# Will this change to a Trainium2 kernel pass its check?

The kernel runs 3 model parts in a row (electra, cnx2, lstm) on the 8 cores of one Trainium2 chip. It is written with Tile and Bass and kept as a source tree under src/, which a build step joins into one file. The check builds it, runs it in the instruction-level simulator with the race detector on, and compares the outputs with a reference. The source before the change passes.

## The change

~~~diff
--- a/src/cnx2/layer.py
+++ b/src/cnx2/layer.py
@@ -2,7 +2,7 @@
 from src.common.exchange import Mail
 from src.common.pe import spin
 def run(env, s, loads):
-    h_mail, y_mail = ([Mail(env, f"c_{n}{h}", renew=h == 0) for h in range(2)] for n in "hy")
+    h_mail, y_mail = ([Mail(env, f"c_{n}{h}", renew=h == 1) for h in range(2)] for n in "hy")
     z_mail = Mail(env, "c_z", renew=True)
     def load(mail):
         env.stream.issue(s, loads.pop(0), gate=(mail.sent, mail.sent.n))
@@ -16,7 +16,7 @@
         prepare.fold_up(env, s, b)
         if b == 0:
             prepare.diagonals(env, s, 1, 2, 5)
-        load(h_mail[0])
+        load(h_mail[1])
         spin(env, s, (1, 0), 3)
         s.need(env.nc.tensor, f"c_wup{b}")
         spin(env, s, (1, 0), 2)
@@ -30,10 +30,8 @@
             prepare.diagonals(env, s, 1, 5, 7)
         response.scale(env, s)
         ffn.down(env, s, b, y_mail)
-        load(y_mail[0])
-        spin(env, s, (3, 1), 2)
-        y_mail[0].sent.hold(env.nc.tensor, y_mail[0].sent.n)
-        spin(env, s, (3, 1), 2)
+        load(y_mail[1])
+        spin(env, s, (3, 1), 3)
         finish.add(env, s, b == 1)
     for h in range(2):
         s.need(env.nc.gpsimd, f"c_y1{h}")
--- a/src/common/views.py
+++ b/src/common/views.py
@@ -5,8 +5,6 @@
     return bass.AP(ap.tensor, ap.offset + start * step, [part, [stride * step, count], [step, width]])
 def spread(ap, count):
     return bass.AP(ap.tensor, ap.offset, [*map(list, ap.ap), [0, count]])
-def same(ap, count):
-    return bass.AP(ap.tensor, ap.offset, [list(ap.ap[0]), [0, count]])
 def repeat(ap, count):
     dims = [list(d) for d in ap.ap]
     return bass.AP(ap.tensor, ap.offset, [dims[0], [0, count], *dims[1:]])
--- a/src/lstm/layer.py
+++ b/src/lstm/layer.py
@@ -9,15 +9,16 @@
 from src.lstm.recur import Recurrence
 Act = mybir.ActivationFunctionType
 PLAN = {
-    4: ["0.project"], 5: ["0.flip", "0.share_x"], 6: ["0.scale", "0.up"], 7: ["0.turn", "0.down0"], 8: ["0.down12", "0.share_parts", "1.project"],
-    9: ["1.flip", "1.share_x", "0.total"], 10: ["0.share_out", "1.scale", "1.up"], 11: ["1.turn", "1.down0", "2.project"],
+    4: ["0.project"], 5: ["0.flip", "0.share_x"], 6: ["0.scale"], 7: ["0.up"], 8: ["0.turn", "0.down0", "1.project"],
+    9: ["1.flip", "1.share_x", "0.down12"], 10: ["0.share_parts", "1.scale", "1.up"], 11: ["2.project", "1.turn"],
 }
-TAIL = ["3.project", "2.flip", "2.share_x", "3.flip", "3.share_x", "1.down12", "1.share_parts", "sqrt", "2.scale", "2.up", "3.scale", "3.up",
+TAIL = ["2.flip", "2.share_x", "3.project", "3.flip", "3.share_x", "0.total", "1.down", "0.share_out", "1.share_parts", "sqrt", "2.scale", "2.up",
+        "3.scale", "3.up",
         "2.turn", "3.turn", "2.down", "2.share_parts", "3.down", "3.share_parts", "1.total", "1.share_out", "2.total", "2.share_out",
         "3.total", "3.share_out"]
 RESIDUAL = {1: 0, 2: 1, 7: 2, 9: 3}
-STORES = {4: "l_y1r", 6: "e_y0all", 11: "l_out0"}
-SPINS = {0: 2, 1: 2, 2: 2, 5: 2, 7: 1, 9: 1}
+STORES = {7: "l_y1r", 8: "e_y0all"}
+SPINS = {0: 2, 1: 2, 2: 2, 3: 1}
 def run(env, s, loads):
     mails = {n: Mail(env, f"l_{n}") for n in ("x0", "x1", "p0", "p1", "p3", "o0", "o1", "o2", "o3")}
     posts = [Post(env, s, g, steps, mails[f"x{g % 2}"], mails[("p0", "p1", "p0", "p3")[g]], mails[f"o{g}"], g == 3) for g, steps in enumerate(TILES)]
@@ -27,17 +28,18 @@
     for i in range(STEPS):
         step(env, s, rec, posts, i, y0)
         if loads:
-            env.stream.issue(s, loads.pop(0), gate=(s.dve, rec.copied))
+            env.stream.issue(s, loads.pop(0), gate=(rec.mails[i % 2].sent, rec.mails[i % 2].sent.n))
         if i in STORES:
             s.done(s.dve, rec.copied, STORES[i])
     assert not loads
     rec.close()
-    rec.mails[(STEPS - 1) % 2].arrived.hold(env.nc.tensor, rec.arrived[STEPS])
     for name in TAIL:
         if name == "sqrt":
             tables.warm(env, s, Act.Sqrt)
-        else:
-            stage(posts, name)
+            continue
+        if name == "3.project":
+            rec.mails[(STEPS - 1) % 2].arrived.hold(env.nc.tensor, rec.arrived[STEPS])
+        stage(posts, name)
     return posts
 def stage(posts, name):
     g, what = name.split(".")
@@ -59,8 +61,6 @@
         for e in (nc.vector, nc.gpsimd):
             rec.mails[(i - 1) % 2].arrived.hold(e, rec.arrived[i])
         next(p for p in posts if i - 1 in p.steps).keep(i - 1)
-    if i == 6:
-        prepare.mlp_gain(env, s, range(9, 12))
     rec.cell(i)
     if i + 1 < STEPS:
         rec.bias(i + 1)
@@ -73,14 +73,14 @@
     if i == 3:
         prepare.mlp_columns(env, s)
         prepare.mlp_bias(env, s)
-        prepare.mlp_mean(env, s, range(0, 6))
-    if i == 4:
-        prepare.mlp_mean(env, s, range(6, 12))
     for name in PLAN.get(i, []):
         stage(posts, name)
     if i in (4, 5):
-        prepare.mlp_gain(env, s, range(3) if i == 4 else range(3, 9))
-    spin(env, s, (3, 1), SPINS.get(i, 0))
+        prepare.mlp_gain(env, s, range(5) if i == 4 else range(5, 12))
+    if i == 6:
+        prepare.mlp_sums(env, s, range(12), (2, 0))
+    if i in SPINS:
+        spin(env, s, (1, (i + 1) % 2), SPINS[i])
     if i < 3:
         rows.turn(env, s, i)
     if i in RESIDUAL:
--- a/src/lstm/plan.py
+++ b/src/lstm/plan.py
@@ -12,7 +12,7 @@
     ("l_h", (128, V), BF16), ("l_hs", (V, 2, 128), BF16),
 ]
 POST_ROWS = [
-    ("l_staged", (27, 128), BF16), ("l_y1r", (128, 3, 768), BF16), ("l_tr", (128, SLOTS, ROWS), BF16), ("l_X", (128, 2, SLOTS, ROWS), BF16), ("l_z", (128, 2, MID), BF16), ("l_mean", (128, MID), F32),
+    ("l_staged", (27, 128), BF16), ("l_y1r", (128, 3, 768), BF16), ("l_tr", (128, SLOTS, ROWS), BF16), ("l_X", (128, 2, SLOTS, ROWS), BF16), ("l_z", (128, 2, MID), BF16), ("l_sums", (128, MID), F32), ("l_zf", (128, MID), F32),
     ("l_hid", (128, 2, 3, ROWS), BF16), ("l_xT", (UNITS // 2, 2, 2, ROWS), BF16), ("l_xs", (128, 2, UNITS), BF16),
 ]
 POST = [
--- a/src/lstm/post.py
+++ b/src/lstm/post.py
@@ -5,7 +5,7 @@
 from src.lstm.config import BATCH, EPS, MID, SLOTS, UNITS, weight_slot
 Act = mybir.ActivationFunctionType
 HALF = UNITS // 2
-RINGS = {"project": (2, 0), "flip": (2, 1), "up": (3, 0), "turn": (2, 1), "down": ((3, 1), (2, 0), (2, 1)), "total": (3, 0)}
+RINGS = {"project": (3, 1), "flip": (2, 1), "up": (3, 0), "turn": (2, 1), "down": ((3, 0), (2, 0), (2, 1)), "total": (3, 1)}
 LAST = {"project": (0, 0), "flip": (0, 1), "up": (1, 0), "turn": (1, 1), "down": ((0, 0), (0, 1), (1, 0)), "total": (1, 1)}
 class Post:
     def __init__(self, env, s, g, steps, x_mail, p_mail, o_mail, last):
@@ -56,42 +56,49 @@
         self.note("kept_read", (s.pe, m))
         s.pe.hold(nc.vector, m)
         self.need(nc.vector, "xres")
-        x = s.dve(nc.vector.tensor_tensor(out=xo, in0=ps, in1=a["l_xres"][0:r, self.ring, :], op=Op.add))
-        s.give(self.banks["project"], s.dve, x)
-        self.note("xo_made", (s.dve, x))
-        s.dve.hold(nc.scalar, x)
-        s.dve.hold(nc.vector, x)
+        self.before("flipped", nc.vector, 2)
         self.before("x_sent", nc.vector, 2)
-        self.before("flipped", nc.scalar, 2)
-        c = s.act(nc.scalar.activation(a["l_xs"][0:r, self.ring, :], xo, Act.Copy))
-        self.note("xs", (s.act, c))
+        x = [s.dve(nc.vector.tensor_tensor(out=out, in0=ps, in1=a["l_xres"][0:r, self.ring, :], op=Op.add)) for out in (a["l_xs"][0:r, self.ring, :], xo)]
+        s.give(self.banks["project"], s.dve, x[1])
+        self.note("xs", (s.dve, x[0]))
+        self.note("xo_made", (s.dve, x[1]))
+        s.dve.hold(nc.vector, x[1])
         st = s.dve(nc.vector.bn_stats(out=a["l_st"][0:r, self.ring, :], in_=xo))
-        self.note("st", (s.dve, st), (s.act, c))
+        self.note("st", (s.dve, st))
         s.done(s.pe, m, "l_hT", "l_tr", "l_wo")
-        s.done(s.act, c, "l_xs", "l_xo")
-        s.done(s.dve, st, "l_xres", "l_xo", "l_st")
+        s.done(s.dve, st, "l_xres", "l_xo", "l_st", "l_xs")
     def flip(self):
-        a, nc, s, r = self.a, self.nc, self.s, self.r
-        ps, xs = s.take(self.banks["flip"]), a["l_xs"][0:r, self.ring, :]
+        a, nc, s, r, n = self.a, self.nc, self.s, self.r, 2 if self.r > BATCH else 4
+        ps, xs, w = s.take(self.banks["flip"]), a["l_xs"][0:r, self.ring, :], UNITS // n
         self.need(nc.tensor, "xs")
-        for h in range(2):
-            mm = transpose(self.env, ps[0:HALF, r * h:r * h + r], xs[:, HALF * h:HALF * h + HALF], a["ident"][0:r, 0:r])
+        for h in range(n):
+            mm = transpose(self.env, ps[0:w, r * h:r * h + r], xs[:, w * h:w * h + w], a["ident"][0:r, 0:r])
         m = s.pe(mm)
         self.note("flipped", (s.pe, m))
-        s.pe.hold(nc.vector, m)
-        self.before("x_sent", nc.vector, 2)
-        c = s.dve(nc.vector.tensor_copy(out=a["l_xT"][:, self.ring, :, 0:r], in_=ps[0:HALF, 0:2 * r].rearrange("p (h r) -> p h r", h=2)))
-        s.give(self.banks["flip"], s.dve, c)
-        self.note("xT", (s.dve, c))
+        s.pe.hold(nc.scalar, m)
+        self.before("x_sent", nc.scalar, 2)
+        out = a["l_xT"][0:w, self.ring, :, :].rearrange("p h r -> p (h r)")[:, 0:n * r]
+        c = s.act(nc.scalar.activation(out, ps[0:w, 0:n * r], Act.Copy))
+        s.give(self.banks["flip"], s.act, c)
+        self.note("xT", (s.act, c))
         s.done(s.pe, m, "l_xs", "ident")
-        s.done(s.dve, c, "l_xT")
+        s.done(s.act, c, "l_xT")
+    def X(self):
+        x = self.a["l_X"][:, self.ring, :, :].rearrange("p s r -> p (s r)")
+        if self.r == BATCH:
+            return x[:, 0:SLOTS * BATCH].rearrange("p (k f) -> p k f", k=3)
+        return x[:, 0:SLOTS * self.r].rearrange("p (s r) -> p s r", s=SLOTS)
     def share_x(self):
         a, env, nc, mail, r, i = self.a, self.env, self.nc, self.x_mail, self.r, self.ring
         self.need(nc.gpsimd, "st")
         self.need(nc.gpsimd, "xT")
         mail.send(env, a["l_stall"][0:r, i, :, :], a["l_st"][0:r, i, :], "repeat", "R p f -> S p R f")
-        for h in range(2):
-            m = mail.send(env, a["l_X"][:, i, 6 * h:6 * h + 6, 0:r], a["l_xT"][:, i, h, 0:r], "repeat", "R (k q) f -> S (q R) k f", k=6, q=16)
+        x, xT = self.X(), a["l_xT"][:, i, :, :].rearrange("p h r -> p (h r)")
+        if r == BATCH:
+            m = mail.send(env, x, xT[0:UNITS // 4, 0:4 * r], "repeat", "R (k q) f -> S (q R) k f", k=3, q=16)
+        else:
+            for h in range(2):
+                m = mail.send(env, x[:, 6 * h:6 * h + 6, :], xT[:, r * h:r * h + r], "repeat", "R (k q) f -> S (q R) k f", k=6, q=16)
         self.note("x", (mail.arrived, m))
         self.note("x_sent", (mail.sent, mail.sent.n))
         env.stream.hold(nc.gpsimd, "l_bmd")
@@ -113,17 +120,23 @@
         ps = s.take(self.banks["up"])[0:r, 0:MID]
         self.need(nc.tensor, "x")
         s.need(nc.tensor, "l_wmup")
+        x = self.X()
         for k in range(SLOTS):
-            mm = nc.tensor.matmul(ps, lhsT=a["l_X"][:, i, k, 0:r], rhs=a["l_wmup"][:, k, :], start=k == 0, stop=k == SLOTS - 1)
+            lhs, w = (x[:, k // 4, BATCH * (k % 4):BATCH * (k % 4) + BATCH], weight_slot(k)) if r == BATCH else (x[:, k, :], k)
+            mm = nc.tensor.matmul(ps, lhsT=lhs, rhs=a["l_wmup"][:, w, :], start=k == 0, stop=k == SLOTS - 1)
         m = s.pe(mm)
         s.pe.hold(nc.vector, m)
         self.need(nc.vector, "scale")
+        s.need(nc.vector, "l_sums")
         self.before("turned", nc.vector, 2)
-        z = s.dve(nc.vector.tensor_scalar_mul(a["l_z"][0:r, i, :], ps, a["l_mv"][0:r, i, 2:3]))
-        s.give(self.banks["up"], s.dve, z)
+        z, mv = a["l_zf"][0:r, :], a["l_mv"][0:r, i, :]
+        m2 = s.dve(nc.vector.scalar_tensor_tensor(out=z, in0=a["l_sums"][0:r, :], scalar=mv[:, 0:1], in1=ps, op0=Op.mult, op1=Op.add))
+        s.give(self.banks["up"], s.dve, m2)
+        s.dve.hold(nc.vector, m2)
+        z = s.dve(nc.vector.tensor_scalar_mul(a["l_z"][0:r, i, :], z, mv[:, 2:3]))
         self.note("z", (s.dve, z))
         s.done(s.pe, m, "l_X", "l_wmup")
-        s.done(s.dve, z, "l_z", "l_mv")
+        s.done(s.dve, z, "l_z", "l_zf", "l_mv", "l_sums")
     def turn(self):
         a, nc, s, r, i = self.a, self.nc, self.s, self.r, self.ring
         ps = s.take(self.banks["turn"])[:, 0:3 * r].rearrange("p (m r) -> p m r", m=3)
@@ -137,13 +150,12 @@
         self.before("hid_read", nc.scalar, 2)
         for m in range(3):
             h = s.act(nc.scalar.activation(a["l_hid"][:, i, m, 0:r], ps[:, m, :], Act.Relu, bias=a["l_bmup"][:, m:m + 1]))
+            self.note(f"hid{m}_", (s.act, h))
         s.give(self.banks["turn"], s.act, h)
-        self.note("hid", (s.act, h))
         s.done(s.pe, mark, "l_z", "ident")
         s.done(s.act, h, "l_hid", "l_bmup")
     def down(self, ns=range(3)):
         a, nc, s, r, i = self.a, self.nc, self.s, self.r, self.ring
-        self.need(nc.tensor, "hid")
         self.env.stream.hold(nc.tensor, "l_wmdown")
         for e in (nc.scalar, nc.vector):
             self.before("p_sent", e, 2)
@@ -151,6 +163,7 @@
             bank = self.banks["down"][n]
             ps = s.take(bank)[0:r, :]
             for m in range(3):
+                self.need(nc.tensor, f"hid{m}_")
                 mm = nc.tensor.matmul(ps, lhsT=a["l_hid"][:, i, m, 0:r], rhs=a["l_wmdown"][:, m, 512 * n:512 * n + 512], start=m == 0, stop=m == 2)
             m = s.pe(mm)
             out = a["l_psend"][0:r, i, 512 * n:512 * n + 512]
--- a/src/lstm/prepare.py
+++ b/src/lstm/prepare.py
@@ -1,8 +1,9 @@
+from concourse import mybir
 from concourse.alu_op_type import AluOpType as Op
 from src.common import columns, fold
 from src.common.arena import BF16
-from src.common.views import same
-from src.lstm.config import BATCH, H, MID, SLOTS, V, weight_slot
+from src.lstm.config import BATCH, MID, SLOTS, V, weight_slot
+Act = mybir.ActivationFunctionType
 def initial(env, s, bank):
     nc, a = env.nc, env.arena
     env.stream.hold(nc.gpsimd, "l_h0")
@@ -37,23 +38,27 @@
     env.stream.hold(nc.tensor, "l_wmup")
     s.need(nc.tensor, "l_colb")
     m = fold.bias(env, s, a["l_wmup"], SLOTS, 3, colb[:, 12:24], col[:, 24:27], a["l_bmup"][:], (3, 1))
-    s.note("l_bmup", (s.dve, m))
-def mlp_mean(env, s, ks):
-    nc, a, colb = env.nc, env.arena, env.arena["l_colb"]
-    ps = (s.take((3, 0)) if ks[0] == 0 else a.banks[3][:, 0, :])[:, 0:MID]
+    s.note("l_bmup", (s.dve, m), (s.pe, s.pe.n))
+    s.done(s.pe, s.pe.n, "l_colb")
+def mlp_gain(env, s, ks):
+    a = env.arena
+    s.need(env.nc.scalar, "l_bmup", "l_colb")
     for k in ks:
-        mm = nc.tensor.matmul(ps, lhsT=same(colb[:, k:k + 1], 128), rhs=a["l_wmup"][:, k, :], start=k == 0, stop=k == SLOTS - 1)
+        w = a["l_wmup"][:, k, :]
+        m = s.act(env.nc.scalar.activation(w, w, Act.Copy, scale=a["l_col"][:, k:k + 1]))
+    s.note("l_wmup", (s.act, m))
+    s.done(s.act, m, "l_wmup", "l_col")
+def mlp_sums(env, s, ks, bank):
+    nc, a = env.nc, env.arena
+    ps = (s.take(bank) if ks[0] == 0 else a.banks[bank[0]][:, bank[1], :])[:, 0:MID]
+    s.need(nc.tensor, "l_wmup")
+    for k in ks:
+        mm = nc.tensor.matmul(ps, lhsT=a["ones"][:], rhs=a["l_wmup"][:, k, :], start=k == 0, stop=k == SLOTS - 1)
     if ks[-1] == SLOTS - 1:
         s.pe.hold(nc.vector, s.pe(mm))
-        m = s.dve(nc.vector.tensor_scalar(out=a["l_mean"][:], in0=ps, scalar1=1.0 / H, scalar2=None, op0=Op.mult))
-        s.give((3, 0), s.dve, m)
-        s.dve.hold(nc.vector, m)
-        s.done(s.pe, s.pe.n, "l_colb")
-def mlp_gain(env, s, ks):
-    a, nc = env.arena, env.nc
-    for k in ks:
-        w = a["l_wmup"][:, k, :]
-        m = s.dve(nc.vector.scalar_tensor_tensor(out=w, in0=w, scalar=a["l_col"][:, k:k + 1], in1=a["l_mean"][:], op0=Op.mult, op1=Op.subtract))
-    s.note("l_wmup", (s.dve, m))
-    s.done(s.dve, m, "l_wmup", "l_col", "l_mean")
+        m = s.dve(nc.vector.tensor_scalar(out=a["l_sums"][:], in0=ps, scalar1=-1.0, scalar2=None, op0=Op.mult))
+        s.give(bank, s.dve, m)
+        s.note("l_sums", (s.dve, m))
+        s.done(s.pe, s.pe.n, "ones", "l_wmup")
+        s.done(s.dve, m, "l_sums")
 
--- a/src/lstm/recur.py
+++ b/src/lstm/recur.py
@@ -7,7 +7,7 @@
 G = 4 * V
 class Recurrence:
     def __init__(self, env, s):
-        self.env, self.s, self.mails = env, s, [Mail(env, f"l_h{i}") for i in range(2)]
+        self.env, self.s, self.mails = env, s, [Mail(env, f"l_h{i}", renew=True) for i in range(2)]
         self.arrived, self.updated = {}, {}
     def bank(self, i):
         return self.env.arena.banks[0][:, i % 2, 0:G]
--- a/src/schedule.py
+++ b/src/schedule.py
@@ -31,8 +31,8 @@
                     lambda i: ((lloads.state(env), cloads.small(env, 1)), (thin("pool", 18, 32),))[i])
         w_in, mlp = lloads.w_in(env), lloads.mlp(env)
         wo, up, md = mlp[0:8], mlp[8:16], mlp[16:19]
-        pauses = [w0[1:] + w1[0:1], w1[1:] + w_in[0:2], w_in[2:6], w_in[6:8] + wo[0:4], wo[4:8] + up[0:4], up[4:8] + lloads.mlp_small(env),
-                  md[0:1], md[1:2], md[2:3]]
+        pauses = [w0[1:] + wo[0:3], w1[0:1] + w_in[0:2], w1[1:] + w_in[2:4], w_in[4:6] + wo[3:5], w_in[6:8] + wo[5:8], [],
+                  lloads.mlp_small(env) + up[0:3], up[3:6], up[6:8], md[0:1], md[1:2], md[2:3]]
         cnx2.run(env, s, pauses)
         posts = lstm.run(env, s, pauses)
         banks = [b[:] for b in env.arena.banks]
~~~

## Review

The diff flips renew in src/cnx2/layer.py and adds renew=True to the mails in src/lstm/recur.py. What does Mail do with renew, and which lines define it, read it or build a Mail across the source?

~~~text
$ grep -rnE 'renew|Mail\(|class Mail|\.sent\b' src
src/electra/leave.py:32:        self.env, self.mail = env, Mail(env, "e_y0")
src/electra/attend.py:13:    mail = Mail(env, "e_mix")
src/electra/attend.py:88:    s.note("e_mix_sent", (mail.sent, mail.sent.n))
src/cnx2/layer.py:5:    h_mail, y_mail = ([Mail(env, f"c_{n}{h}", renew=h == 0) for h in range(2)] for n in "hy")
src/cnx2/layer.py:6:    z_mail = Mail(env, "c_z", renew=True)
src/cnx2/layer.py:8:        env.stream.issue(s, loads.pop(0), gate=(mail.sent, mail.sent.n))
src/cnx2/layer.py:35:        y_mail[0].sent.hold(env.nc.tensor, y_mail[0].sent.n)
src/cnx2/ffn.py:49:        mail[0].sent.hold(e, mail[0].sent.n)
src/cnx2/ffn.py:50:        mail[1].sent.hold(e, mail[1].sent.n)
src/common/exchange.py:3:class Mail:
src/common/exchange.py:4:    def __init__(self, env, name, renew=False):
src/common/exchange.py:5:        self.name, self.renew, self.outs = name, renew, []
src/common/exchange.py:10:        self.sent = Line(env.tc, f"{self.name}_out{len(self.outs) or ''}", env.nc.gpsimd.remote_dma_broadcast_local_sem_inc)
src/common/exchange.py:11:        self.outs.append(self.sent)
src/common/exchange.py:12:        env.transfers.append(self.sent)
src/common/exchange.py:14:        if self.renew and self.sent.n:
src/common/exchange.py:16:        env.nc.gpsimd.remote_dma_broadcast_einops(dst, src, self.arrived.sem, self.sent.sem, sizes=sizes or None, **{kind: pattern})
src/common/exchange.py:18:        self.sent.n += self.sent.step
src/common/exchange.py:25:    a, mail = env.arena, Mail(env, "hello")
src/lstm/recur.py:10:        self.env, self.s, self.mails = env, s, [Mail(env, f"l_h{i}") for i in range(2)]
src/lstm/recur.py:56:        mail.sent.hold(nc.vector, mail.sent.n)
src/lstm/layer.py:22:    mails = {n: Mail(env, f"l_{n}") for n in ("x0", "x1", "p0", "p1", "p3", "o0", "o1", "o2", "o3")}
src/lstm/post.py:96:        self.note("x_sent", (mail.sent, mail.sent.n))
src/lstm/post.py:180:        self.note("p_sent", (self.p_mail.sent, self.p_mail.sent.n))
src/lstm/post.py:181:        self.s.done(self.p_mail.sent, self.p_mail.sent.n, "l_psend")
src/lstm/post.py:201:        self.note("o_sent", (self.o_mail.sent, self.o_mail.sent.n))
src/lstm/post.py:202:        self.s.done(self.o_mail.sent, self.o_mail.sent.n, "l_own")
~~~

The grep showed that renew is read at src/common/exchange.py lines 5 and 14, and that sent is a Line built at line 10. How do send and the arrival count work there, and what guards a change of the sent semaphore?

~~~text
$ cat -n src/common/exchange.py | sed -n '1,50p'
1	from src.common.lines import Line
2	ARRIVED = 16
3	class Mail:
4	    def __init__(self, env, name, renew=False):
5	        self.name, self.renew, self.outs = name, renew, []
6	        self.arrived = Line(env.tc, f"{name}_in", ARRIVED, fresh=True)
7	        env.transfers.append(self.arrived)
8	        self.own(env)
9	    def own(self, env):
10	        self.sent = Line(env.tc, f"{self.name}_out{len(self.outs) or ''}", env.nc.gpsimd.remote_dma_broadcast_local_sem_inc)
11	        self.outs.append(self.sent)
12	        env.transfers.append(self.sent)
13	    def send(self, env, dst, src, kind, pattern, **sizes):
14	        if self.renew and self.sent.n:
15	            self.own(env)
16	        env.nc.gpsimd.remote_dma_broadcast_einops(dst, src, self.arrived.sem, self.sent.sem, sizes=sizes or None, **{kind: pattern})
17	        self.arrived.n += ARRIVED
18	        self.sent.n += self.sent.step
19	        return self.arrived.n
20	    def close(self, s, dst, src):
21	        s.done(self.arrived, self.arrived.n, *dst)
22	        for sent in self.outs:
23	            s.done(sent, sent.n, *src)
24	def hello(env, s):
25	    a, mail = env.arena, Mail(env, "hello")
26	    s.need(env.nc.gpsimd, "half")
27	    mail.send(env, a["hello"][:].rearrange("p (r f) -> p r f", f=1), a["half"][0:1, 0:1], "repeat", "R p f -> S p R f")
28	    mail.close(s, ["hello"], ["half"])
~~~

Line 14 showed that a renewing mail takes a new sent Line at each later send, while arrived stays one Line. The PLAN and TAIL hunks of src/lstm/layer.py reorder share_parts, total and share_out: what do they wait on?

~~~text
$ cat -n src/lstm/post.py | sed -n '143,222p'
143	        s.done(s.act, h, "l_hid", "l_bmup")
144	    def down(self, ns=range(3)):
145	        a, nc, s, r, i = self.a, self.nc, self.s, self.r, self.ring
146	        self.need(nc.tensor, "hid")
147	        self.env.stream.hold(nc.tensor, "l_wmdown")
148	        for e in (nc.scalar, nc.vector):
149	            self.before("p_sent", e, 2)
150	        for n in ns:
151	            bank = self.banks["down"][n]
152	            ps = s.take(bank)[0:r, :]
153	            for m in range(3):
154	                mm = nc.tensor.matmul(ps, lhsT=a["l_hid"][:, i, m, 0:r], rhs=a["l_wmdown"][:, m, 512 * n:512 * n + 512], start=m == 0, stop=m == 2)
155	            m = s.pe(mm)
156	            out = a["l_psend"][0:r, i, 512 * n:512 * n + 512]
157	            if n == 1:
158	                s.pe.hold(nc.scalar, m)
159	                mark = (s.act, s.act(nc.scalar.activation(out, ps, Act.Copy)))
160	            else:
161	                s.pe.hold(nc.vector, m)
162	                mark = (s.dve, s.dve(nc.vector.tensor_copy(out=out, in_=ps)))
163	            self.note(f"part{n}_", mark)
164	            s.give(bank, *mark)
165	        self.note("hid_read", (s.pe, m))
166	        s.done(s.pe, s.pe.n, "l_hid", "l_wmdown")
167	        s.done(s.act, s.act.n, "l_psend")
168	        s.done(s.dve, s.dve.n, "l_psend")
169	    def down0(self):
170	        self.down([0])
171	    def down12(self):
172	        self.down([1, 2])
173	    def share_parts(self):
174	        r = self.r
175	        for n in range(3):
176	            self.need(self.nc.gpsimd, f"part{n}_")
177	        m = self.p_mail.send(self.env, self.a["l_precv"][0:r, self.g, :, :], self.a["l_psend"][0:r, self.ring, :], "rearrange", "R p (S f) -> S p R f")
178	        self.note("precv", (self.p_mail.arrived, m))
179	        self.s.done(self.p_mail.arrived, m, "l_precv")
180	        self.note("p_sent", (self.p_mail.sent, self.p_mail.sent.n))
181	        self.s.done(self.p_mail.sent, self.p_mail.sent.n, "l_psend")
182	    def total(self):
183	        a, nc, s, g, r = self.a, self.nc, self.s, self.g, self.r
184	        ps = s.take(self.banks["total"])[0:r, 0:UNITS]
185	        self.need(nc.tensor, "precv")
186	        for k in range(8):
187	            mm = nc.tensor.matmul(ps, lhsT=a["ident"][0:r, 0:r], rhs=a["l_precv"][0:r, g, k, :], start=k == 0, stop=k == 7)
188	        m = s.pe(mm)
189	        s.pe.hold(nc.vector, m)
190	        self.need(nc.vector, "xo")
191	        self.before("o_sent", nc.vector, 2)
192	        self.note("own", (s.dve, s.dve(nc.vector.tensor_tensor(out=a["l_own"][0:r, self.ring, :], in0=ps, in1=a["l_xo"][0:r, g, :], op=Op.add))))
193	        s.give(self.banks["total"], s.dve, s.dve.n)
194	        s.done(s.pe, m, "l_precv", "ident")
195	        s.done(s.dve, s.dve.n, "l_own", "l_xo")
196	    def share_out(self):
197	        r = self.r
198	        self.need(self.nc.gpsimd, "own")
199	        m = self.o_mail.send(self.env, self.a[f"l_out{self.g}"][0:r, :, :], self.a["l_own"][0:r, self.ring, :], "repeat", "R p f -> S p R f")
200	        self.s.done(self.o_mail.arrived, m, f"l_out{self.g}")
201	        self.note("o_sent", (self.o_mail.sent, self.o_mail.sent.n))
202	        self.s.done(self.o_mail.sent, self.o_mail.sent.n, "l_own")
203	    def store(self):
204	        row = BATCH * self.steps[0]
205	        self.nc.sync.dma_start(out=self.env.outs[2][row:row + self.r, :], in_=self.a[f"l_out{self.g}"][0:self.r, :, :].rearrange("p r f -> p (r f)"))
~~~

The diff changes parts of the first half of src/lstm/post.py, where Post, need, note, before and the rings are set. Which bank does each step take, what does before(name, engine, 2) wait on, and which slots do two posts share?

~~~text
$ cat -n src/lstm/post.py | sed -n '1,80p'
1	from concourse import bass, mybir
2	from concourse.alu_op_type import AluOpType as Op
3	from src.common import norm
4	from src.common.pe import transpose
5	from src.lstm.config import BATCH, EPS, MID, SLOTS, UNITS, weight_slot
6	Act = mybir.ActivationFunctionType
7	HALF = UNITS // 2
8	RINGS = {"project": (2, 0), "flip": (2, 1), "up": (3, 0), "turn": (2, 1), "down": ((3, 1), (2, 0), (2, 1)), "total": (3, 0)}
9	LAST = {"project": (0, 0), "flip": (0, 1), "up": (1, 0), "turn": (1, 1), "down": ((0, 0), (0, 1), (1, 0)), "total": (1, 1)}
10	class Post:
11	    def __init__(self, env, s, g, steps, x_mail, p_mail, o_mail, last):
12	        self.env, self.s, self.g, self.a, self.nc, self.steps, self.last = env, s, g, env.arena, env.nc, steps, last
13	        self.r, self.ring, self.banks = BATCH * len(steps), g % 2, LAST if last else RINGS
14	        self.x_mail, self.p_mail, self.o_mail = x_mail, p_mail, o_mail
15	    def note(self, key, *marks):
16	        self.s.note(f"{key}{self.g}", *marks)
17	    def need(self, engine, *keys):
18	        self.s.need(engine, *(f"{key}{self.g}" for key in keys))
19	    def before(self, key, engine, n=1):
20	        if self.g >= n:
21	            self.s.need(engine, f"{key}{self.g - n}")
22	    def residual(self):
23	        a, g, r, row = self.a, self.g, self.r, BATCH * self.steps[0]
24	        rows = slice(row % 128, row % 128 + r)
25	        src = a["l_y1r"][rows, row // 128, bass.ds(self.env.pid["pool"] % 4 * UNITS, UNITS)]
26	        self.s.need(self.nc.gpsimd, f"l_y1r{row // 128}")
27	        self.env.stream.hold(self.nc.gpsimd, "l_bo")
28	        self.before("xo_made", self.nc.gpsimd, 2)
29	        if rows.start:
30	            self.s.pool.hold(self.nc.gpsimd, self.s.pool.n)
31	        self.note("xres", (self.s.pool, self.s.pool(self.nc.gpsimd.tensor_tensor(out=a["l_xres"][0:r, self.ring, :], in0=src, in1=a["l_bo"][rows, :], op=Op.add))))
32	        if rows.start:
33	            self.s.pool.hold(self.nc.gpsimd, self.s.pool.n)
34	        self.s.done(self.s.pool, self.s.pool.n, "l_bo", "l_xres")
35	    def keep(self, step):
36	        a, s, k = self.a, self.s, BATCH * self.steps.index(step)
37	        if self.r == BATCH:
38	            return
39	        if k == 0:
40	            self.before("kept_read", self.nc.vector)
41	        m = s.dve(self.nc.vector.tensor_copy(out=a["l_tr"][:, :, k:k + BATCH], in_=a["l_hT"][:, step + 1, :].rearrange("p (c b) -> p c b", b=BATCH)))
42	        self.note("kept", (s.dve, m))
43	        s.done(s.dve, m, "l_tr", "l_hT")
44	    def project(self):
45	        a, nc, s, g, r = self.a, self.nc, self.s, self.g, self.r
46	        ps, xo = s.take(self.banks["project"])[0:r, 0:UNITS], a["l_xo"][0:r, g, :]
47	        if r == BATCH:
48	            h = lambda c: a["l_hT"][:, self.steps[0] + 1, BATCH * c:BATCH * c + BATCH]
49	        else:
50	            self.need(nc.tensor, "kept")
51	            h = lambda c: a["l_tr"][:, c, 0:r]
52	        self.env.stream.hold(nc.tensor, "l_wo")
53	        for c in range(SLOTS):
54	            mm = nc.tensor.matmul(ps, lhsT=h(c), rhs=a["l_wo"][:, weight_slot(c), :], start=c == 0, stop=c == SLOTS - 1)
55	        m = s.pe(mm)
56	        self.note("kept_read", (s.pe, m))
57	        s.pe.hold(nc.vector, m)
58	        self.need(nc.vector, "xres")
59	        x = s.dve(nc.vector.tensor_tensor(out=xo, in0=ps, in1=a["l_xres"][0:r, self.ring, :], op=Op.add))
60	        s.give(self.banks["project"], s.dve, x)
61	        self.note("xo_made", (s.dve, x))
62	        s.dve.hold(nc.scalar, x)
63	        s.dve.hold(nc.vector, x)
64	        self.before("x_sent", nc.vector, 2)
65	        self.before("flipped", nc.scalar, 2)
66	        c = s.act(nc.scalar.activation(a["l_xs"][0:r, self.ring, :], xo, Act.Copy))
67	        self.note("xs", (s.act, c))
68	        st = s.dve(nc.vector.bn_stats(out=a["l_st"][0:r, self.ring, :], in_=xo))
69	        self.note("st", (s.dve, st), (s.act, c))
70	        s.done(s.pe, m, "l_hT", "l_tr", "l_wo")
71	        s.done(s.act, c, "l_xs", "l_xo")
72	        s.done(s.dve, st, "l_xres", "l_xo", "l_st")
73	    def flip(self):
74	        a, nc, s, r = self.a, self.nc, self.s, self.r
75	        ps, xs = s.take(self.banks["flip"]), a["l_xs"][0:r, self.ring, :]
76	        self.need(nc.tensor, "xs")
77	        for h in range(2):
78	            mm = transpose(self.env, ps[0:HALF, r * h:r * h + r], xs[:, HALF * h:HALF * h + HALF], a["ident"][0:r, 0:r])
79	        m = s.pe(mm)
80	        self.note("flipped", (s.pe, m))
~~~

Lines 177 and 185 showed that share_parts counts on p_mail.arrived and total waits on that count; sent guards l_psend. Does src/lstm/layer.py share the p0 mail between posts 0 and 2, and what stands between 0.total and 2.share_parts in each order?

~~~text
$ cat -n src/lstm/layer.py | sed -n '9,88p'
9	from src.lstm.recur import Recurrence
10	Act = mybir.ActivationFunctionType
11	PLAN = {
12	    4: ["0.project"], 5: ["0.flip", "0.share_x"], 6: ["0.scale", "0.up"], 7: ["0.turn", "0.down0"], 8: ["0.down12", "0.share_parts", "1.project"],
13	    9: ["1.flip", "1.share_x", "0.total"], 10: ["0.share_out", "1.scale", "1.up"], 11: ["1.turn", "1.down0", "2.project"],
14	}
15	TAIL = ["3.project", "2.flip", "2.share_x", "3.flip", "3.share_x", "1.down12", "1.share_parts", "sqrt", "2.scale", "2.up", "3.scale", "3.up",
16	        "2.turn", "3.turn", "2.down", "2.share_parts", "3.down", "3.share_parts", "1.total", "1.share_out", "2.total", "2.share_out",
17	        "3.total", "3.share_out"]
18	RESIDUAL = {1: 0, 2: 1, 7: 2, 9: 3}
19	STORES = {4: "l_y1r", 6: "e_y0all", 11: "l_out0"}
20	SPINS = {0: 2, 1: 2, 2: 2, 5: 2, 7: 1, 9: 1}
21	def run(env, s, loads):
22	    mails = {n: Mail(env, f"l_{n}") for n in ("x0", "x1", "p0", "p1", "p3", "o0", "o1", "o2", "o3")}
23	    posts = [Post(env, s, g, steps, mails[f"x{g % 2}"], mails[("p0", "p1", "p0", "p3")[g]], mails[f"o{g}"], g == 3) for g, steps in enumerate(TILES)]
24	    rec, y0 = Recurrence(env, s), leave.Share(env)
25	    tables.warm(env, s, Act.Sigmoid)
26	    rows.gather(env, s)
27	    for i in range(STEPS):
28	        step(env, s, rec, posts, i, y0)
29	        if loads:
30	            env.stream.issue(s, loads.pop(0), gate=(s.dve, rec.copied))
31	        if i in STORES:
32	            s.done(s.dve, rec.copied, STORES[i])
33	    assert not loads
34	    rec.close()
35	    rec.mails[(STEPS - 1) % 2].arrived.hold(env.nc.tensor, rec.arrived[STEPS])
36	    for name in TAIL:
37	        if name == "sqrt":
38	            tables.warm(env, s, Act.Sqrt)
39	        else:
40	            stage(posts, name)
41	    return posts
42	def stage(posts, name):
43	    g, what = name.split(".")
44	    getattr(posts[int(g)], what)()
45	def step(env, s, rec, posts, i, y0):
46	    nc = env.nc
47	    if i == 0:
48	        env.stream.hold(nc.tensor, "l_bin", "l_win", "l_wback")
49	        s.need(nc.tensor, "part", "l_start")
50	        rec.bias(0)
51	        rec.gates_h(0, stop=False)
52	        s.need(nc.tensor, "y1t_first0")
53	        rec.gates_x(0, (0, 1, 2, 6, 7, 8))
54	        s.need(nc.tensor, "y1t_first1")
55	        rec.ready = s.pe(rec.gates_x(0, (3, 4, 5, 9, 10, 11), stop=True))
56	        s.need(nc.tensor, "y1t")
57	    else:
58	        rec.gates_h(i)
59	        for e in (nc.vector, nc.gpsimd):
60	            rec.mails[(i - 1) % 2].arrived.hold(e, rec.arrived[i])
61	        next(p for p in posts if i - 1 in p.steps).keep(i - 1)
62	    if i == 6:
63	        prepare.mlp_gain(env, s, range(9, 12))
64	    rec.cell(i)
65	    if i + 1 < STEPS:
66	        rec.bias(i + 1)
67	        rec.gates_x(i + 1, range(0, 8))
68	    rec.share(i)
69	    if i < 4:
70	        y0.quarter(s, i)
71	    if i + 1 < STEPS:
72	        rec.gates_x(i + 1, range(8, SLOTS))
73	    if i == 3:
74	        prepare.mlp_columns(env, s)
75	        prepare.mlp_bias(env, s)
76	        prepare.mlp_mean(env, s, range(0, 6))
77	    if i == 4:
78	        prepare.mlp_mean(env, s, range(6, 12))
79	    for name in PLAN.get(i, []):
80	        stage(posts, name)
81	    if i in (4, 5):
82	        prepare.mlp_gain(env, s, range(3) if i == 4 else range(3, 9))
83	    spin(env, s, (3, 1), SPINS.get(i, 0))
84	    if i < 3:
85	        rows.turn(env, s, i)
86	    if i in RESIDUAL:
87	        posts[RESIDUAL[i]].residual()
~~~

The diff adds renew=True to the h mails in src/lstm/recur.py and gates stream loads on their sent Line; it also moves spins to bank (1, x). What do the cell, the h send and its waits in recur.py hold on, and which banks are used?

~~~text
$ cat -n src/lstm/recur.py | sed -n '1,80p'
1	from concourse import mybir
2	from concourse.alu_op_type import AluOpType as Op
3	from src.common.arena import BF16
4	from src.common.exchange import Mail
5	from src.lstm.config import BATCH, CT, SLOTS, V, XK, weight_slot
6	Act = mybir.ActivationFunctionType
7	G = 4 * V
8	class Recurrence:
9	    def __init__(self, env, s):
10	        self.env, self.s, self.mails = env, s, [Mail(env, f"l_h{i}") for i in range(2)]
11	        self.arrived, self.updated = {}, {}
12	    def bank(self, i):
13	        return self.env.arena.banks[0][:, i % 2, 0:G]
14	    def gates(self, i, lhs, w, slots, start=False, stop=False):
15	        ps = self.bank(i)
16	        for c in slots:
17	            for j in range(CT):
18	                mm = self.env.nc.tensor.matmul(ps[BATCH * j:BATCH * j + BATCH, :].rearrange("p (g v) -> p g v", g=4), lhsT=lhs(c),
19	                                               rhs=w(c)[:, :, V * j:V * j + V], start=start and c == 0, stop=stop and c == slots[-1])
20	        return mm
21	    def bias(self, i):
22	        a = self.env.arena
23	        self.s.take((0, i % 2))
24	        return self.gates(i, lambda c: a["part"][:], lambda c: a["l_bin"][:], [0], start=True)
25	    def gates_x(self, i, slots, stop=False):
26	        a = self.env.arena
27	        return self.gates(i, lambda c: a["y1t"][:, c % XK, BATCH * i:BATCH * i + BATCH], lambda c: a["l_win"][:, c, :, :], slots, stop=stop)
28	    def gates_h(self, i, stop=True):
29	        a, nc = self.env.arena, self.env.nc
30	        if i in self.arrived:
31	            self.mails[(i - 1) % 2].arrived.hold(nc.tensor, self.arrived[i])
32	        mm = self.gates(i, lambda c: a["l_hT"][:, i, BATCH * c:BATCH * c + BATCH], lambda c: a["l_wback"][:, weight_slot(c), :, :], range(SLOTS), stop=stop)
33	        self.ready = self.s.pe(mm) if stop else None
34	    def cell(self, i):
35	        s, nc, a = self.s, self.env.nc, self.env.arena
36	        ps, gc, m2 = self.bank(i), a["l_gc"], a["l_m"]
37	        iff, o = a["l_if"][:, i % 2, :], a["l_o"][:, i % 2, :]
38	        s.pe.hold(nc.scalar, self.ready)
39	        s.act(nc.scalar.activation(gc[:, 0:V], ps[:, 2 * V:3 * V], Act.Tanh))
40	        m = s.act(nc.scalar.activation(iff, ps[:, 0:2 * V], Act.Sigmoid))
41	        s.act.hold(nc.vector, m)
42	        p = s.dve(nc.vector.tensor_tensor(out=m2[:], in0=iff, in1=gc[:], op=Op.mult))
43	        s.give((0, i % 2), s.act, s.act(nc.scalar.activation(o, ps[:, 3 * V:4 * V], Act.Sigmoid)))
44	        s.dve.hold(nc.vector, p)
45	        u = s.dve(nc.vector.tensor_tensor(out=gc[:, V:2 * V], in0=m2[:, 0:V], in1=m2[:, V:2 * V], op=Op.add))
46	        s.dve.hold(nc.scalar, u)
47	        t = s.act(nc.scalar.activation(a["l_tc"][:], gc[:, V:2 * V], Act.Tanh))
48	        s.act.hold(nc.vector, t)
49	        self.updated[i] = s.dve(nc.vector.tensor_tensor(out=a["l_h"][:], in0=o, in1=a["l_tc"][:], op=Op.mult))
50	    def share(self, i):
51	        env, s, nc, a = self.env, self.s, self.env.nc, self.env.arena
52	        pt, hs, mail = s.take((1, i % 2)).bitcast(BF16)[0:V, 0:128], a["l_hs"][:, i % 2, :], self.mails[i % 2]
53	        s.dve.hold(nc.tensor, self.updated[i])
54	        m = s.pe(nc.tensor.transpose(pt, a["l_h"][:], a["ident"][:]))
55	        s.pe.hold(nc.vector, m)
56	        mail.sent.hold(nc.vector, mail.sent.n)
57	        m = s.dve(nc.vector.tensor_copy(out=hs, in_=pt))
58	        s.give((1, i % 2), s.dve, m)
59	        s.dve.hold(nc.gpsimd, m)
60	        self.copied = m
61	        dst = a["l_hT"][:, i + 1, :].rearrange("p (k f) -> p k f", k=3)
62	        self.arrived[i + 1] = mail.send(env, dst, hs, "repeat", "R (k q) f -> S (q R) k f", k=3, q=16)
63	    def close(self):
64	        s = self.s
65	        s.done(s.pe, s.pe.n, "l_hT", "l_wback", "l_win", "y1t", "l_bin", "part", "l_h")
66	        s.done(s.act, s.act.n, "l_if", "l_o", "l_gc", "l_tc")
67	        s.done(s.dve, s.dve.n, "l_if", "l_o", "l_gc", "l_m", "l_tc", "l_h", "l_hs")
68	        for mail in self.mails:
69	            mail.close(s, ["l_hT"], ["l_hs"])
~~~

Lines 6 and 10 of exchange.py build Line objects, with fresh=True for arrivals. What wait does Line.hold emit in src/common/lines.py, and does it guard against increments from a later send on the same semaphore?

~~~text
$ cat -n src/common/lines.py | sed -n '1,80p'
1	from contextlib import contextmanager
2	class Line:
3	    def __init__(self, tc, name, step=1, fresh=False):
4	        self.sem, self.step, self.n, self.name = tc.alloc_semaphore(name, fresh=fresh), step, 0, name
5	    def __call__(self, inst):
6	        inst.then_inc(self.sem, self.step)
7	        self.n += self.step
8	        return self.n
9	    def hold(self, engine, mark):
10	        engine.wait_ge(self.sem, mark)
11	class Section:
12	    def __init__(self, env, done):
13	        self.env, self.done_at, self.board, self.credit = env, done, {}, {}
14	        self.pe, self.act, self.dve, self.pool = env.lines
15	    def done(self, line, mark, *names):
16	        whole = [self.env.arena[n][:] if isinstance(n, str) else self.env.arena.pair_of(n) for n in names]
17	        self.done_at.setdefault((line.sem, mark), []).extend(whole)
18	    def close_lines(self):
19	        for line in (*self.env.lines, *self.env.transfers):
20	            if line.n:
21	                self.done_at.setdefault((line.sem, line.n), [])
22	    def note(self, name, *marks):
23	        self.board[name] = marks
24	    def need(self, engine, *names):
25	        for name in names:
26	            for line, mark in self.board[name]:
27	                line.hold(engine, mark)
28	    def meet(self, *engines):
29	        for engine in engines:
30	            for line in self.env.lines:
31	                line.hold(engine, line.n)
32	    def give(self, bank, line, mark):
33	        self.credit[bank] = (line, mark)
34	    def take(self, bank):
35	        if bank in self.credit:
36	            line, mark = self.credit.pop(bank)
37	            line.hold(self.env.nc.tensor, mark)
38	        return self.env.arena.banks[bank[0]][:, bank[1], :]
39	@contextmanager
40	def section(env, name):
41	    done = {}
42	    with env.tc.tile_critical(name=name, done=done):
43	        sec = Section(env, done)
44	        yield sec
45	        sec.close_lines()
~~~

Layer.py line 23 gives posts 0 and 2 one mail p0; the new TAIL puts 0.total after 3.share_x, and the lines show nothing of a peer's 0.total before 2.share_parts. Which rules does the race detector state for semaphore waits and remote increments?

~~~text
$ grep -rnE '[Ss]emaphore[ -_]race|SemaphoreRace|racy|ambiguous|race[ _]detect' docs
(library or docs, not printed)
~~~

Lines.py line 10 shows a plain greater-or-equal wait with no guard. In src/cnx2/layer.py, from the diff, how many pauses does the load helper consume, so that the reordered weight pieces are issued before the steps that need them?

~~~text
$ cat -n src/cnx2/layer.py | sed -n '1,50p'
1	from src.cnx2 import conv, ffn, finish, prepare, response
2	from src.common.exchange import Mail
3	from src.common.pe import spin
4	def run(env, s, loads):
5	    h_mail, y_mail = ([Mail(env, f"c_{n}{h}", renew=h == 0) for h in range(2)] for n in "hy")
6	    z_mail = Mail(env, "c_z", renew=True)
7	    def load(mail):
8	        env.stream.issue(s, loads.pop(0), gate=(mail.sent, mail.sent.n))
9	    s.meet(env.nc.scalar, env.nc.vector)
10	    for b in range(2):
11	        conv.norm(env, s, conv.conv(env, s, b, lambda k: k % 4 if b == 0 else k))
12	        conv.share(env, s, h_mail)
13	        if b == 0:
14	            finish.enter(env, s)
15	        finish.residual(env, s, b)
16	        prepare.fold_up(env, s, b)
17	        if b == 0:
18	            prepare.diagonals(env, s, 1, 2, 5)
19	        load(h_mail[0])
20	        spin(env, s, (1, 0), 3)
21	        s.need(env.nc.tensor, f"c_wup{b}")
22	        spin(env, s, (1, 0), 2)
23	        ffn.up(env, s, b)
24	        response.share(env, s, b, z_mail)
25	        load(z_mail)
26	        spin(env, s, (3, 0), 2)
27	        s.need(env.nc.tensor, "c_gs")
28	        spin(env, s, (3, 0), 2)
29	        if b == 0:
30	            prepare.diagonals(env, s, 1, 5, 7)
31	        response.scale(env, s)
32	        ffn.down(env, s, b, y_mail)
33	        load(y_mail[0])
34	        spin(env, s, (3, 1), 2)
35	        y_mail[0].sent.hold(env.nc.tensor, y_mail[0].sent.n)
36	        spin(env, s, (3, 1), 2)
37	        finish.add(env, s, b == 1)
38	    for h in range(2):
39	        s.need(env.nc.gpsimd, f"c_y1{h}")
40	        m = h_mail[h].send(env, env.arena["y1all"][:, h, :, :], env.arena["c_y1"][:, h, :], "repeat", "R p f -> S p R f")
41	        s.note(f"y1all{h}", (h_mail[h].arrived, m))
42	        h_mail[h].close(s, [f"c_hall{h}", "y1all"], [f"c_h{h}", "c_y1"])
43	        y_mail[h].close(s, ["c_recv"], ["c_send"])
44	    z_mail.close(s, ["c_sizes"], ["c_ssq"])
~~~

In cnx2/layer.py, lines 19, 25 and 33 consume six pauses, so the up pieces fall in lstm steps 0 to 2. Where does lib/concourse name a check on semaphore waits and unordered increments?

~~~text
$ grep -rnE 'class \w*(Race|Conflict|Hazard)\w*|[Ss]emaphore.{0,60}(race|unordered|not ordered|happens)|race.{0,60}semaphore|(increment|inc)s? .{0,60}(race|unordered|concurrent)' lib/concourse
(library or docs, not printed)
~~~

From the diff, weight_slot(k) now indexes l_wmup in up when r == BATCH, and spin takes bank (1, x): what do weight_slot, TILES, BATCH and ROWS equal, and does spin take and give its bank?

~~~text
$ grep -rnE 'weight_slot|^TILES|^BATCH|^SLOTS|^ROWS|^MID|^UNITS|^STEPS|def spin|take\(|give\(|\"ones\"|\"xo\"' src
src/electra/config.py:1:ROWS, D, HEADS, E, FF = 640, 512, 8, 64, 2048
src/electra/config.py:6:TILES = ROWS // 128
src/electra/rows.py:26:        s.give((0, h), dve, m)
src/electra/rows.py:38:        ps = s.take((0, half))[0:KEEP, 0:HALF]
src/electra/leave.py:11:        ps = s.take(bank)[:, 0:WIN]
src/electra/leave.py:17:            s.give(bank, act, act(nc.scalar.activation(xb[:, k, :], ps, Act.Identity, bias=col[:, 12 + k:13 + k], scale=col[:, 8 + k:9 + k])))
src/electra/leave.py:20:            s.give(bank, dve, dve(nc.vector.tensor_scalar(out=xb[:, k, :], in0=ps, scalar1=col[:, 8 + k:9 + k], scalar2=col[:, 12 + k:13 + k], op0=Op.mult, op1=Op.add)))
src/electra/ffn.py:17:        ps = s.take(bank)[:, 0:KEEP]
src/electra/ffn.py:27:        s.give(bank, *evac[k])
src/electra/ffn.py:35:        bank = s.take(BANKS[g])
src/electra/ffn.py:39:            nc.tensor.matmul(ps, lhsT=a["e_brow"][:, 128 * m:128 * m + 128], rhs=a["ones"][:, 0:KEEP], start=True, stop=False)
src/electra/ffn.py:46:        s.give(BANKS[g], act, done[g])
src/electra/ffn.py:57:        ps = s.take((0, half))[0:KEEP, 0:HALF]
src/electra/attend.py:20:            ps = s.take((n % 2, i))
src/electra/attend.py:33:            s.give((n % 2, i), act, expd[n])
src/electra/attend.py:41:        ps = s.take(bank)
src/electra/attend.py:50:        s.give(bank, act, copied[n])
src/electra/attend.py:53:        mx = s.take(bank)[0:64, 0:128]
src/electra/attend.py:61:        s.give(bank, dve, kept[n])
src/electra/qkv.py:14:        ps = s.take(bank)
src/electra/qkv.py:25:        s.give(bank, *copied[t])
src/electra/qkv.py:40:        s.give((2, i), act, act(nc.scalar.activation(a["e_kT"][:, cols], a.banks[2][64:128, i, 0:width], Act.Identity, bias=a["e_bqk32"][64:128, :])))
src/electra/qkv.py:58:    s.give((3, 0), dve, m)
src/cnx2/response.py:21:    bank, den, sc, hid = s.take((3, 1)), a["c_den"], a["c_scale"], a["c_hid"]
src/cnx2/response.py:30:    s.give((3, 1), dve, m)
src/cnx2/conv.py:13:        ps = s.take((0, h))[:, PAD:PAD + HALF]
src/cnx2/conv.py:31:    total = s.take((2, 1))[:, PAD:PAD + OWN]
src/cnx2/conv.py:35:            mm = nc.tensor.matmul(total, lhsT=a["ones"][:], rhs=a["c_u"][:, k, :], start=k == 0, stop=k == KT - 1)
src/cnx2/conv.py:40:    s.give((2, 1), dve, m)
src/cnx2/conv.py:42:    squares = s.take((2, 0))[:, PAD:PAD + OWN]
src/cnx2/conv.py:46:        s.give((0, h), dve, m)
src/cnx2/conv.py:51:            mm = nc.tensor.matmul(squares, lhsT=a["ones"][:], rhs=a["c_sq"][:, k, :], start=k == 0, stop=k == KT - 1)
src/cnx2/conv.py:55:    s.give((2, 0), act, m)
src/cnx2/finish.py:23:        bank = s.take((3, h))
src/cnx2/finish.py:33:            s.give((3, h), dve, marks[h])
src/cnx2/finish.py:42:        s.give((3, h), dve, m)
src/cnx2/ffn.py:10:    s.need(nc.tensor, f"c_wup{b}", "ones", "zeros")
src/cnx2/ffn.py:12:        zero(env, s.take((k // 2, k % 2)))
src/cnx2/ffn.py:13:    ps = [s.take(bank)[:, PAD:PAD + POS] for bank in UP]
src/cnx2/ffn.py:31:        s.give(UP[m], act, g)
(92 lines in all)
~~~

The lstm config and spin lines fell outside the printed lines, so weight_slot and spin stay open; the earlier grep pointed to SemaphoreRace at lib/concourse/race_detector.pyi line 42. Which waits with unordered remote increments does that stub call a SemaphoreRace?

~~~text
$ cat -n lib/concourse/race_detector.pyi | sed -n '38,117p'
(library or docs, not printed)
~~~

The stub lines showed that SemaphoreRace exists, but no rule text for it. Still open: weight_slot, the spin banks, memory placement and the exact semaphore rule. Does the p0 arrival count, raised by 2.share_parts while a peer's 0.total may still wait, stop the changed kernel?

## Verdict

1. The change delays 0.share_parts to step 10 and 0.total to TAIL, past 3.share_x. Layer.py line 23 still gives posts 0 and 2 one mail, p0. Exchange.py line 6 builds one arrived Line, line 17 adds 16 per send, and renew touches sent only.
2. Before: 0.total stood at step 9. On each core its wait (post.py line 185) preceded the transpose and send of h at steps 10 and 11, and TAIL held arrived[STEPS] first (line 35). So a peer's 2.share_parts followed every core's wait.
3. Now: 2.share_parts needs 2.down, hence x from peers for posts 2 and 3. A peer can send both before its PE passes 0.total. The hold before 3.project also precedes 0.total. 1.total follows 2.share_parts, so it does not hold 2.share_parts back. A peer's second p0 increment can meet the wait for 16.
4. Closed: 3.share_x overwrites l_X after 3.project, whose hold on the last h follows 1.up on each PE. Cnx2 lines 19, 25 and 33 consume six pauses in two rounds, so the up pieces are issued in steps 0 to 2, before mlp_bias. Before l_hs is rewritten, recur.py line 56 waits on that h mail's latest sent Line.
5. Open: weight_slot order, spin banks and placement of l_zf. They weigh less than step 3; the likely outcome is a semaphore race on l_p0_in.

Forecast: semaphore race.

## The check

~~~text
tile_stack_electra_cnx2_lstm.py: 41 modules, 1658 lines
E   concourse.bass_interp.WorkerRaceCondition: Worker process crashed during simulation: 1 (exit code 1), 3 (exit code 1), 4 (exit code 1), 5 (exit code 1), 6 (exit code 1), 7 (exit code 1)
E   Worker 1 raised bass_rust.SemaphoreRace: core 4 (I-3946) increments semaphore 152:l_p0_in from 18 to 20 and is ordered neither after PE's earlier waits for it nor after every update those waits counted: on hardware it may be what one of them saw instead.
E   (The other workers' errors are in this exception's `raised`, and on stderr.)
1 failed
~~~

## Finding the cause

Worker 1 raised SemaphoreRace: core 4 raises l_p0_in from 18 to 20 unordered with PE's earlier waits. Which lines of the changed src/lstm name the p mails, p_mail or the p_sent and precv marks that a separate mail for post 2 would touch?

~~~text
$ grep -rnE '"p0"|p_mail|p_sent|precv|"0\.total"|l_p[0-9]' src
src/lstm/layer.py:15:TAIL = ["2.flip", "2.share_x", "3.project", "3.flip", "3.share_x", "0.total", "1.down", "0.share_out", "1.share_parts", "sqrt", "2.scale", "2.up",
src/lstm/layer.py:23:    mails = {n: Mail(env, f"l_{n}") for n in ("x0", "x1", "p0", "p1", "p3", "o0", "o1", "o2", "o3")}
src/lstm/layer.py:24:    posts = [Post(env, s, g, steps, mails[f"x{g % 2}"], mails[("p0", "p1", "p0", "p3")[g]], mails[f"o{g}"], g == 3) for g, steps in enumerate(TILES)]
src/lstm/plan.py:21:    ("l_psend", (128, 2, H), BF16), ("l_precv", (128, 4, 8, UNITS), BF16),
src/lstm/post.py:11:    def __init__(self, env, s, g, steps, x_mail, p_mail, o_mail, last):
src/lstm/post.py:14:        self.x_mail, self.p_mail, self.o_mail = x_mail, p_mail, o_mail
src/lstm/post.py:161:            self.before("p_sent", e, 2)
src/lstm/post.py:190:        m = self.p_mail.send(self.env, self.a["l_precv"][0:r, self.g, :, :], self.a["l_psend"][0:r, self.ring, :], "rearrange", "R p (S f) -> S p R f")
src/lstm/post.py:191:        self.note("precv", (self.p_mail.arrived, m))
src/lstm/post.py:192:        self.s.done(self.p_mail.arrived, m, "l_precv")
src/lstm/post.py:193:        self.note("p_sent", (self.p_mail.sent, self.p_mail.sent.n))
src/lstm/post.py:194:        self.s.done(self.p_mail.sent, self.p_mail.sent.n, "l_psend")
src/lstm/post.py:198:        self.need(nc.tensor, "precv")
src/lstm/post.py:200:            mm = nc.tensor.matmul(ps, lhsT=a["ident"][0:r, 0:r], rhs=a["l_precv"][0:r, g, k, :], start=k == 0, stop=k == 7)
src/lstm/post.py:207:        s.done(s.pe, m, "l_precv", "ident")
~~~

The grep showed lines 23 and 24 of src/lstm/layer.py giving posts 0 and 2 the mail p0, and post.py lines 190 to 194 using whichever mail a post holds. Does a mail of its own for post 2 clear the SemaphoreRace and let the check finish?

The message, raised by worker 1 (core 0), names PE's earlier waits on l_p0_in and core 4's increment from 18 to 20, beyond the 16 that 0.total waits for. Layer.py line 24 gives posts 0 and 2 the same mail, so 0.total's wait for 16 (post.py line 198) and the increments of 2.share_parts (line 190) meet on one semaphore. The change moved 0.total from step 9 to TAIL, after 2.share_x and 3.share_x. Previously each core's PE passed that wait before its h sends of steps 10 and 11, and later peers' sends followed those. Now a peer whose PE has passed its own 0.total can finish 2.up, 2.turn and 2.down once the x data are there and send post 2's parts while core 0 may still wait for post 0's parts. The new TAIL order set it off.

~~~diff
--- a/src/lstm/layer.py
+++ b/src/lstm/layer.py
@@ -20,8 +20,8 @@
 STORES = {7: "l_y1r", 8: "e_y0all"}
 SPINS = {0: 2, 1: 2, 2: 2, 3: 1}
 def run(env, s, loads):
-    mails = {n: Mail(env, f"l_{n}") for n in ("x0", "x1", "p0", "p1", "p3", "o0", "o1", "o2", "o3")}
-    posts = [Post(env, s, g, steps, mails[f"x{g % 2}"], mails[("p0", "p1", "p0", "p3")[g]], mails[f"o{g}"], g == 3) for g, steps in enumerate(TILES)]
+    mails = {n: Mail(env, f"l_{n}") for n in ("x0", "x1", "p0", "p1", "p2", "p3", "o0", "o1", "o2", "o3")}
+    posts = [Post(env, s, g, steps, mails[f"x{g % 2}"], mails[f"p{g}"], mails[f"o{g}"], g == 3) for g, steps in enumerate(TILES)]
     rec, y0 = Recurrence(env, s), leave.Share(env)
     tables.warm(env, s, Act.Sigmoid)
     rows.gather(env, s)
~~~

With a p2 mail, l_p0_in gets increments from 0.share_parts alone, so its wait for 16 can no longer be met by later sends, and the SemaphoreRace should vanish. The check likely passes; the weight_slot order, spin banks and tile placement were not read and remain the doubt.

~~~text
tile_stack_electra_cnx2_lstm.py: 41 modules, 1658 lines
Relative error of output 0 in the simulator: 4.167e-03
Relative error of output 1 in the simulator: 5.171e-03
Relative error of output 2 in the simulator: 6.088e-03
1 passed
~~~

## Why

In src/lstm/layer.py, posts 0 and 2 shared the mail p0, so 0.share_parts and 2.share_parts raised one arrival semaphore, l_p0_in. The change moved 0.total, whose PE wait on that count stands in src/lstm/post.py, from step 9 to TAIL, behind 2.share_x and 3.share_x. The first run raised SemaphoreRace: core 4's increment of l_p0_in from 18 to 20 was ordered neither after PE's earlier waits nor after every update those waits counted. Giving post 2 its own mail, p2, with 0.total left in TAIL, made the check pass. No run moved 0.total back alone.

In these runs, posts 0 and 2 sharing l_p0_in held with 0.total at step 9, ahead of the later h sends, and failed with it in TAIL after 3.share_x, where separate mails held.

Read before the verdict: src/common/exchange.py:1-50, src/lstm/post.py:143-222, src/lstm/post.py:1-80, src/lstm/layer.py:9-88, src/lstm/recur.py:1-80, src/common/lines.py:1-80, src/cnx2/layer.py:1-50, lib/concourse/race_detector.pyi:38-117.
